# Will this change to a Trainium2 kernel pass its check?

The kernel runs 3 model parts in a row (ditl, mixerb, mamba370) on the 8 cores of one Trainium2 chip. It is written with Tile and Bass and kept as a source tree under src/, which a build step joins into one file. The check builds it, runs it in the instruction-level simulator with the race detector on, and compares the outputs with a reference. The source before the change passes.

## The change

~~~diff
--- a/src/common/consts.py
+++ b/src/common/consts.py
@@ -1,7 +1,7 @@
 import numpy as np
 from concourse import mybir
 ALU = mybir.AluOpType
-NEVER = -1e30
+NEVER = -(2.0**100)
 EPSILONS = (1e-6, 1e-5)
 def dram(nc):
     return nc.inline_tensor(np.eye(256, dtype=np.float32), name="const_eye")
--- a/src/common/memory_map.py
+++ b/src/common/memory_map.py
@@ -98,6 +98,7 @@
 _put("y0_rows_a", [128, 2, 1024], BF16, "fin", "end")
 _put("ht", [128, 2, 768], BF16, "tok0", "tok1", at=BUFFERS["w_mod_a"][0])
 _put("u", [128, 3, 768], BF16, "tok0", "tok1")
+_put("tu_root", [128, 2, 384], BF16, "tok0", "tok1")
 _put("x1m", [128, 2, 768], BF16, "tok0", "sum1")
 _put("xc", [128, 2, 768], BF16, "chan0", "chan1")
 _put("hidm", [128, 3, 256], BF16, "chan0", "chan1")
--- a/src/common/mlp.py
+++ b/src/common/mlp.py
@@ -1,23 +1,23 @@
 from concourse import mybir
 ACTF = mybir.ActivationFunctionType
 N = 256
-def up_gelu(prog, sec, w, tiles, hid, bias, banks, ready=None, free=()):
+def up_gelu(prog, sec, w, tiles, hid, bias, banks, ready=None):
     nc, pe, act = prog.nc, prog.pe, prog.act
     outs = [prog.banks.f32(banks[m])[:, 0:N] for m in range(hid.shape[1])]
-    last, done = len(tiles) - 1, {}
+    order = [k for k, _ in ready] if ready else list(range(len(tiles)))
+    done = {}
     def step(m, k):
-        inst = nc.tensor.matmul(outs[m], w[:, k, m * 128 : (m + 1) * 128], tiles[k], start=k == 0, stop=k == last)
-        if k == last:
+        inst = nc.tensor.matmul(outs[m], w[:, k, m * 128 : (m + 1) * 128], tiles[k], start=k == order[0], stop=k == order[-1])
+        if k == order[-1]:
             done[m] = pe.up(inst)
     if ready:
-        for k in range(last + 1):
-            pe.after(ready[k])
+        for k, mark in ready:
+            pe.after(mark)
             for m in range(len(outs)):
-                pe.after(free[m] if k == 0 and m < len(free) else None)
                 step(m, k)
     else:
         for m in range(len(outs)):
-            for k in range(last + 1):
+            for k in range(len(tiles)):
                 step(m, k)
     made = []
     for m, out in enumerate(outs):
--- a/src/mixerb/channel_mix.py
+++ b/src/mixerb/channel_mix.py
@@ -5,7 +5,7 @@
     sb = prog.sb
     hc, hid = sb("hc"), sb("hidm")
     bias = sb("col_b")[:, B_UP[block] : B_UP[block] + 3]
-    made = up_gelu(prog, sec, sb(f"cu{block}"), [hc[:, ft, :] for ft in range(FT)], hid, bias, UP_BANKS, ready, (None, None, copied[0]))
+    made = up_gelu(prog, sec, sb(f"cu{block}"), [hc[:, ft, :] for ft in range(FT)], hid, bias, UP_BANKS, ready)
     down_parts(prog, sec, sb(f"cd{block}"), hid, sb(f"partm{block}"), made, DOWN, free=(copied[0], copied[1], None, made[0]))
     idle.table(prog, "exp")
     sec.hold(prog.pe, hc)
--- a/src/mixerb/channel_norm.py
+++ b/src/mixerb/channel_norm.py
@@ -1,49 +1,50 @@
 from concourse import mybir
 from src.common import idle
-from src.common.norms import inverse_root, root_and_shift, stats_from
-from src.mixerb.config import B_C, B_TD, EPS, FT, G_C, HALF, MEAN, RSTD, SHIFT, TURN_BANKS, VAR, WARM_BANK, X1_PAIRS
+from src.common.norms import inverse_root, stats_from
+from src.mixerb.config import B_C, B_TD, EPS, G_C, HALF, MEAN, RSTD, TURN_BANKS, VAR, WARM_BANK, X1_PAIRS
 ALU, ACTF = mybir.AluOpType, mybir.ActivationFunctionType
+ORDER = (4, 5, 0, 1, 2, 3)
 def normalize(prog, sec, block, mixed):
     nc, sb, banks = prog.nc, prog.sb, prog.banks
     pe, act, dve = prog.pe, prog.act, prog.dve
     x1, xc, hc, st, col = sb("x1m"), sb("xc"), sb("hc"), sb("stat3"), sb("col_b")
     wide = [banks.wide(p, HALF) for p in X1_PAIRS]
     halves = lambda t, j: t[:, j, :].rearrange("p (n f) -> p n f", n=2)
-    stats = []
+    rooted = []
     for j in range(2):
+        s = st[:, j, :]
         dve.after(mixed[j])
-        stats.append(stats_from(prog, [wide[j][:, 0, :], wide[j][:, 1, :]], st[:, j, :]))
-        if j == 0:
-            s = st[:, 0, :]
-            root = inverse_root(prog, s[:, RSTD : RSTD + 1], s[:, VAR : VAR + 1], EPS, stats[0])
-    shift = root_and_shift(prog, st[:, 1, :], EPS)
-    dve.after(root)
-    normed = [dve.up(nc.vector.tensor_scalar(halves(xc, 0), wide[0], s[:, MEAN : MEAN + 1], s[:, RSTD : RSTD + 1], ALU.subtract, ALU.mult))]
-    td_bias = [col[:, B_TD[block] + j : B_TD[block] + j + 1] for j in range(2)]
-    copied = [dve.up(nc.vector.tensor_scalar(halves(x1, 0), wide[0], td_bias[0], None, ALU.add))]
-    s = st[:, 1, :]
-    act.after(shift)
-    normed.append(act.up(nc.scalar.activation(halves(xc, 1), wide[1], ACTF.Identity, bias=s[:, SHIFT : SHIFT + 1], scale=s[:, RSTD : RSTD + 1])))
+        m = stats_from(prog, [wide[j][:, 0, :], wide[j][:, 1, :]], s)
+        rooted.append(inverse_root(prog, s[:, RSTD : RSTD + 1], s[:, VAR : VAR + 1], EPS, m))
     idle.table(prog, "gelu")
     idle.keep_warm(prog, sec, WARM_BANK, 14)
+    place = lambda ft: (TURN_BANKS[ft // 4], ft % 4 * 256)
     for j in range(2):
-        pe.after(normed[j])
-        for ft in range(FT):
-            c = ft % 3 * 256 + j * 128
-            inst = nc.tensor.transpose(banks.b16(TURN_BANKS[ft // 3])[:, c : c + 128], xc[:, j, ft * 128 : (ft + 1) * 128], sb("ident")[:])
-            if ft == 2:
-                half = pe.up(inst)
-        whole = pe.up(inst)
-    made = []
-    for ft in range(FT):
-        src = banks.b16(TURN_BANKS[ft // 3])[:, ft % 3 * 256 : (ft % 3 + 1) * 256]
-        gain, bias = col[:, G_C[block] + ft : G_C[block] + ft + 1], col[:, B_C[block] + ft : B_C[block] + ft + 1]
-        dve.after(half if ft == 0 else whole if ft == 3 else None)
-        made.append(dve.up(nc.vector.tensor_scalar(hc[:, ft, :], src, gain, bias, ALU.mult, ALU.add)))
-    dve.after(normed[1])
-    copied.append(dve.up(nc.vector.tensor_scalar(halves(x1, 1), wide[1], td_bias[1], None, ALU.add)))
+        s = st[:, j, :]
+        dve.after(rooted[j])
+        pe.after(dve.up(nc.vector.tensor_scalar(halves(xc, j), wide[j], s[:, MEAN : MEAN + 1], s[:, RSTD : RSTD + 1], ALU.subtract, ALU.mult)))
+        for ft in ORDER:
+            bank, c = place(ft)
+            inst = nc.tensor.transpose(banks.b16(bank)[:, c + j * 128 : c + (j + 1) * 128], xc[:, j, ft * 128 : (ft + 1) * 128], sb("ident")[:])
+            if ft == ORDER[1]:
+                on_act = pe.up(inst)
+        turned = pe.up(inst)
+    act.after(on_act)
+    dve.after(turned)
+    made = {}
+    for ft in ORDER:
+        bank, c = place(ft)
+        src, scale, shift = banks.b16(bank)[:, c : c + 256], col[:, G_C[block] + ft : G_C[block] + ft + 1], col[:, B_C[block] + ft : B_C[block] + ft + 1]
+        if ft >= 4:
+            made[ft] = act.up(nc.scalar.activation(hc[:, ft, :], src, ACTF.Identity, bias=shift, scale=scale))
+        else:
+            made[ft] = dve.up(nc.vector.tensor_scalar(hc[:, ft, :], src, scale, shift, ALU.mult, ALU.add))
+    copied = []
+    for j in range(2):
+        bias = col[:, B_TD[block] + j : B_TD[block] + j + 1]
+        copied.append(dve.up(nc.vector.tensor_scalar(halves(x1, j), wide[j], bias, None, ALU.add)))
     sec.hold(pe, xc, sb("ident"))
     sec.hold(dve, xc, hc, col, x1, st, *banks.pairs)
-    sec.hold(act, xc, st, sb("eps"), *banks.pairs)
-    return made, copied
+    sec.hold(act, hc, col, st, sb("eps"), banks.pair(TURN_BANKS[0] // 2))
+    return [(ft, made[ft]) for ft in (0, 4, 1, 2, 5, 3)], copied
 
--- a/src/mixerb/config.py
+++ b/src/mixerb/config.py
@@ -9,6 +9,6 @@
 ROW_BANKS, X1_PAIRS, TURN_BANKS = (6, 7), (3, 0), (2, 3)
 WARM_ROWS = 0
 WARM_BANK = 4
-UP_BANKS, SUM_BANK = (4, 5, 6), 2
+UP_BANKS, SUM_BANK = (4, 5, 3), 2
 DOWN = ((7, (0, 1)), (0, (2, 3)), (1, (4,)), (4, (5,)))
 
--- a/src/mixerb/plan.py
+++ b/src/mixerb/plan.py
@@ -1,9 +1,9 @@
 from src.mixerb import channel_mix, channel_norm, sums, token_mix, token_norm
 def mix(prog, block, every):
     with prog.section(f"block{block}") as sec:
-        ready, read = token_norm.normalize(prog, sec, block, every)
+        ready, scaled = token_norm.normalize(prog, sec, block, every)
         token_mix.mix_bias(prog, sec, block)
-        mixed = token_mix.mix(prog, sec, block, every, ready, read)
+        mixed = token_mix.mix(prog, sec, block, every, ready, scaled)
         normed, copied = channel_norm.normalize(prog, sec, block, mixed)
         channel_mix.run(prog, sec, block, normed, copied)
     prog.exchange.scatter(f"partm{block}", prog.sb(f"partm{block}"))
--- a/src/mixerb/token_mix.py
+++ b/src/mixerb/token_mix.py
@@ -11,21 +11,20 @@
             for n in range(2):
                 nc.tensor.matmul(prog.banks.wide(m, HALF)[:, n, :], tu[:, j, m * 128 : (m + 1) * 128], bias[:, n * HALF : (n + 1) * HALF],
                                  start=j == 0, stop=False)
-def mix(prog, sec, block, every, ready, read):
+def mix(prog, sec, block, every, ready, scaled):
     nc, sb, banks = prog.nc, prog.sb, prog.banks
     pe, act = prog.pe, prog.act
-    h, u, tu, td = sb("ht"), sb("u"), sb(f"tu{block}"), sb(f"td{block}")
+    h, u, tu, td = sb("ht"), sb("u"), sb("tu_root"), sb(f"td{block}")
     sec.hold(pe, h, tu, td, u, every, sb("ident"))
     made = []
     up = lambda j, m, n: nc.tensor.matmul(banks.wide(m, HALF)[:, n, :], tu[:, j, m * 128 : (m + 1) * 128], h[:, j, n * HALF : (n + 1) * HALF],
                                           start=False, stop=j == 1)
-    pe.after(ready[0])
+    pe.after(ready[0], scaled)
     for m in range(3):
         for n in range(2):
             up(0, m, n)
-    pe.after(*read)
+    pe.after(ready[1])
     residual(prog, every, 0)
-    pe.after(ready[1])
     for m in range(3):
         up(1, m, 0)
         act.after(pe.up(up(1, m, 1)))
--- a/src/mixerb/token_norm.py
+++ b/src/mixerb/token_norm.py
@@ -3,30 +3,27 @@
 from src.common.norms import inverse_root, stats_from
 from src.common.store import turn_tile
 from src.mixerb.config import EPS, FT, HALF, MEAN, ROW_BANKS, RSTD, VAR, WARM_ROWS
-ALU = mybir.AluOpType
+ALU, ACTF = mybir.AluOpType, mybir.ActivationFunctionType
 D = FT * 128
 def normalize(prog, sec, block, every):
-    nc, sb, pe, dve = prog.nc, prog.sb, prog.pe, prog.dve
+    nc, sb, pe, act, dve = prog.nc, prog.sb, prog.pe, prog.act, prog.dve
     st, h, gain = sb("stat3"), sb("ht"), sb(f"g_t{block}")
     x = [prog.banks.b16(b)[:, 0:D] for b in ROW_BANKS]
     idle.keep_warm(prog, sec, WARM_ROWS, 10)
     turned = [pe.up(turn_tile(prog, prog.banks.b16(ROW_BANKS[j]), [every], j)) for j in range(2)]
-    rooted = []
+    ready = []
     for j in range(2):
         s = st[:, j, :]
         dve.after(turned[j])
         m = stats_from(prog, [x[j][:, 0:HALF], x[j][:, HALF:D]], s)
-        rooted.append(inverse_root(prog, s[:, RSTD : RSTD + 1], s[:, VAR : VAR + 1], EPS, m))
+        dve.after(m)
+        ready.append(dve.up(nc.vector.scalar_tensor_tensor(h[:, j, :], x[j], s[:, MEAN : MEAN + 1], gain[:], ALU.subtract, ALU.mult)))
+        act.after(inverse_root(prog, s[:, RSTD : RSTD + 1], s[:, VAR : VAR + 1], EPS, m))
+        scaled = act.up(nc.scalar.activation(sb("tu_root")[:, j, :], sb(f"tu{block}")[:, j, :], ACTF.Copy, scale=s[:, RSTD : RSTD + 1]))
     idle.table(prog, "gelu")
-    read, ready = [], []
-    for j in range(2):
-        s = st[:, j, :]
-        dve.after(rooted[j])
-        read.append(dve.up(nc.vector.tensor_scalar(h[:, j, :], x[j], s[:, MEAN : MEAN + 1], s[:, RSTD : RSTD + 1], ALU.subtract, ALU.mult)))
-        dve.after(read[j])
-        ready.append(dve.up(nc.vector.tensor_tensor(h[:, j, :], h[:, j, :], gain[:], ALU.mult)))
+    sec.hold(act, sb(f"tu{block}"), sb("tu_root"))
     sec.hold(pe, every, sb("ident"))
-    sec.hold(prog.act, st, sb("eps"))
+    sec.hold(act, st, sb("eps"))
     sec.hold(dve, st, h, gain)
-    return ready, read
+    return ready, scaled
 
~~~

## Review

The diff moves UP_BANKS from bank 6 to bank 3, while TURN_BANKS (2, 3) and X1_PAIRS (3, 0) stay, so PSUM sharing is the first concern. Which lines in src/ name these bank constants or define the bank accessors f32, b16, wide and pair?

~~~text
$ grep -rnE '_BANKS?\b|X1_PAIRS|WARM_ROWS|DOWN\b|def (f32|b16|wide|pair|pairs)|class .*Bank|banks\.(pair|wide|f32|b16)' src
src/ditl/norm1.py:7:WARM_BANK, COLUMN_BANK = 4, 7
src/ditl/norm1.py:25:        idle.keep_warm(prog, sec, WARM_BANK, 6)
src/ditl/norm1.py:31:                inst = nc.tensor.transpose(prog.banks.b16(ft // 2)[:, c : c + 128], xh[:, j, ft * 128 : (ft + 1) * 128], sb("ident")[:])
src/ditl/norm1.py:33:                idle.keep_warm(prog, sec, WARM_BANK, 3)
src/ditl/norm1.py:35:                consts.turn_columns(prog, sec, "a", COLUMN_BANK)
src/ditl/norm1.py:38:        sec.free(pe.up(inst), xh, sb("ident"), prog.banks.pair(0), prog.banks.pair(1))
src/ditl/proj.py:8:BANKS, WARM_BANK = (0, 1), 5
src/ditl/proj.py:19:            out = prog.banks.f32(BANKS[b])
src/ditl/proj.py:27:            att = prog.banks.f32(BANKS[b])[:, 0:128].rearrange("p (f t) -> p f t", f=4)
src/ditl/proj.py:33:        sec.free(ready, prog.banks.pair(0))
src/ditl/proj.py:35:            idle.keep_warm(prog, sec, WARM_BANK, 5)
src/ditl/proj.py:37:        idle.keep_warm(prog, sec, WARM_BANK, 2 if half == "b" else 4)
src/ditl/mix.py:3:O_BANKS, T_BANK = (4, 5), 6
src/ditl/mix.py:13:        out = prog.banks.f32(O_BANKS[tile % 2])
src/ditl/mix.py:37:        turned = prog.banks.b16(T_BANK)[:, 0:128]
src/ditl/mod.py:4:BANK, COND_BANK = 6, 4
src/ditl/mod.py:8:    w, cond, mine, ps = sb("w_mod_" + part), sb("cond"), sb("mod_mine_" + part), prog.banks.f32(BANK)
src/ditl/mod.py:12:        row, col = sb("cond_in"), prog.banks.f32(COND_BANK)[:, 0:1]
src/ditl/mod.py:17:        sec.free(m, prog.banks.pair(COND_BANK // 2))
src/ditl/mod.py:26:    sec.free(m, mine, prog.banks.pair(BANK // 2))
src/ditl/fold.py:9:    out = prog.banks.f32(BANK)[:, 0:4]
src/ditl/fold.py:17:        sec.free(m, bias, shift, prog.banks.pair(BANK // 2))
src/ditl/own.py:9:    xo, xoT, bank = sb("xo"), sb("xoT"), prog.banks.b16(BANK)
src/ditl/finish.py:8:BANK, ROW_BANKS = 0, (6, 7)
src/ditl/finish.py:12:    out = prog.banks.f32(BANK)[:, 0 : FT * OWN]
src/ditl/finish.py:19:        sec.free(m, prog.banks.pair(BANK // 2))
src/ditl/finish.py:27:        turn_rows(prog, sec, parts, rows, ROW_BANKS, (prog.act, prog.dve))
src/ditl/attention.py:4:S_BANKS, PT_BANKS = (0, 1, 2), (3, 7)
src/ditl/attention.py:20:            prob, bank = sb(f"prob{u % 4}"), banks.b16(PT_BANKS[u % 2])
src/ditl/attention.py:40:        sec.hold(act, *banks.pairs)
src/ditl/attention.py:41:        sec.hold(dve, banks.pair(1), banks.pair(3), banks.pair(2))
src/ditl/attention.py:46:    scores, neg_max = prog.banks.f32(S_BANKS[u % 3]), st[:, NEG_MAX + u : NEG_MAX + u + 1]
src/ditl/ffn.py:7:UP_BANKS, DOWN = (0, 1, 2, 3), ((4, (0, 1)), (5, (2, 3)), (6, (4, 5)), (7, (6, 7)))
src/ditl/ffn.py:12:        up_gelu(prog, sec, sb("w_up"), [h2[:, :, ft, :] for ft in range(FT)], hid, sb("b_up")[:], UP_BANKS)
src/ditl/ffn.py:21:        down_parts(prog, sec, sb("w_dn"), hid, sb("part_" + half), None, DOWN)
src/ditl/qkv.py:6:Q_BANK, K_BANK, V_BANK = 4, 7, 6
src/ditl/qkv.py:7:WARM_BANK = 5
src/ditl/qkv.py:19:            src = banks.b16(ft // 2)[:, ft % 2 * 512 : (ft % 2 + 1) * 512]
src/ditl/qkv.py:26:        sec.free(made[3], banks.pair(0))
src/ditl/qkv.py:27:        sec.free(made[1], banks.pair(0))
(143 lines in all)
~~~

The list stopped at 40 of 143 lines before src/mixerb, and did not show the accessor definitions. The diff uses banks.wide and banks.pair inside prog.banks. Which lines of src/common name banks, hold, free and section, and where are they defined?

~~~text
$ grep -rnE 'def |class |banks' src/common
src/common/idle.py:2:def table(prog, name):
src/common/idle.py:4:def keep_warm(prog, sec, bank, n):
src/common/idle.py:6:        inst = prog.nc.tensor.matmul(prog.banks.f32(bank), prog.sb("ident")[:], prog.sb("zeros")[:], start=True, stop=True)
src/common/idle.py:7:    sec.free(prog.pe.up(inst), prog.sb("zeros"), prog.sb("ident"), prog.banks.pair(bank // 2))
src/common/arena.py:4:def _bytes(shape, dtype):
src/common/arena.py:9:def check_plan():
src/common/arena.py:16:class Arena:
src/common/arena.py:17:    def __init__(self, nc):
src/common/arena.py:26:    def __getitem__(self, name):
src/common/banks.py:4:class Banks:
src/common/banks.py:5:    def __init__(self, nc):
src/common/banks.py:7:    def pair(self, i):
src/common/banks.py:9:    def f32(self, bank):
src/common/banks.py:11:    def b16(self, bank):
src/common/banks.py:13:    def wide(self, i, cols):
src/common/stream.py:2:class Queue:
src/common/stream.py:3:    def __init__(self, tc, name, engine):
src/common/stream.py:8:class Stream:
src/common/stream.py:9:    def __init__(self, prog):
src/common/stream.py:13:    def run(self, name, loads, queue="sp", after=None):
src/common/lanes.py:3:class Lane:
src/common/lanes.py:4:    def __init__(self, tc, name, engine):
src/common/lanes.py:7:    def up(self, inst):
src/common/lanes.py:11:    def after(self, *marks):
src/common/lanes.py:15:class Section:
src/common/lanes.py:16:    def __init__(self, prog, name):
src/common/lanes.py:18:    def __enter__(self):
src/common/lanes.py:24:    def free(self, mark, *tensors):
src/common/lanes.py:26:    def hold(self, lane, *tensors):
src/common/lanes.py:28:    def loaded(self, sem, count, *tensors):
src/common/lanes.py:30:    def __exit__(self, kind, value, trace):
src/common/lanes.py:38:def make_lanes(tc):
src/common/mlp.py:4:def up_gelu(prog, sec, w, tiles, hid, bias, banks, ready=None, free=()):
src/common/mlp.py:6:    outs = [prog.banks.f32(banks[m])[:, 0:N] for m in range(hid.shape[1])]
src/common/mlp.py:8:    def step(m, k):
src/common/mlp.py:27:    for i, pair in enumerate(sorted({b // 2 for b in banks})):
src/common/mlp.py:28:        last = max(m for m in range(len(made)) if banks[m] // 2 == pair)
src/common/mlp.py:29:        sec.free(made[last], prog.banks.pair(pair))
src/common/mlp.py:31:def down_parts(prog, sec, w, hid, part, made, groups, whole=None, free=()):
src/common/mlp.py:39:            out = prog.banks.f32(bank)
(96 lines in all)
~~~

The grep placed class Banks in src/common/banks.py at lines 4 to 13, and showed up_gelu freeing pairs at mlp.py:27-29. The diff's UP_BANKS and banks.pair calls go through Banks. How large is each bank view, and which two banks form each pair?

~~~text
$ cat -n src/common/banks.py | sed -n '1,30p'
1	from concourse import mybir
2	F32, BF16 = mybir.dt.float32, mybir.dt.bfloat16
3	WORDS = 512
4	class Banks:
5	    def __init__(self, nc):
6	        self.pairs = [nc.alloc_psum_tensor(f"pair{i}", [128, 2 * WORDS], F32) for i in range(4)]
7	    def pair(self, i):
8	        return self.pairs[i]
9	    def f32(self, bank):
10	        return self.pairs[bank // 2][:, bank % 2 * WORDS : (bank % 2 + 1) * WORDS]
11	    def b16(self, bank):
12	        return self.f32(bank).bitcast(BF16)
13	    def wide(self, i, cols):
14	        return self.pairs[i][:].rearrange("p (b c) -> p b c", b=2)[:, :, :cols]
~~~

The grep placed Lane, Section and make_lanes in src/common/lanes.py at lines 3 to 38. The diff changes which lanes are held and which marks are waited on. What do up, after, free and hold do, and what does the section exit order?

~~~text
$ cat -n src/common/lanes.py | sed -n '1,60p'
1	from concourse import mybir
2	ENGINES = ("pe", "act", "dve", "pool")
3	class Lane:
4	    def __init__(self, tc, name, engine):
5	        self.name, self.eng, self.n = name, engine, 0
6	        self.sem = tc.alloc_semaphore("lane_" + name)
7	    def up(self, inst):
8	        inst.then_inc(self.sem, 1)
9	        self.n += 1
10	        return (self, self.n)
11	    def after(self, *marks):
12	        for m in marks:
13	            if m is not None:
14	                self.eng.wait_ge(m[0].sem, m[1])
15	class Section:
16	    def __init__(self, prog, name):
17	        self.prog, self.name, self.done, self.held = prog, name, {}, []
18	    def __enter__(self):
19	        for lane in self.prog.lanes:
20	            lane.n = 0
21	        self.guard = self.prog.tc.tile_critical(name=self.name, done=self.done)
22	        self.guard.__enter__()
23	        return self
24	    def free(self, mark, *tensors):
25	        self.done.setdefault((mark[0].sem, mark[1]), []).extend(t[:] for t in tensors)
26	    def hold(self, lane, *tensors):
27	        self.held.append((lane, tensors))
28	    def loaded(self, sem, count, *tensors):
29	        self.done.setdefault((sem, count), []).extend(t[:] for t in tensors)
30	    def __exit__(self, kind, value, trace):
31	        if kind is None:
32	            for lane, tensors in [h for h in self.held if h[0].n]:
33	                self.free((lane, lane.n), *tensors)
34	            for lane in self.prog.lanes:
35	                if lane.n:
36	                    self.done.setdefault((lane.sem, lane.n), [])
37	        return self.guard.__exit__(kind, value, trace)
38	def make_lanes(tc):
39	    nc = tc.nc
40	    return [Lane(tc, n, e) for n, e in zip(ENGINES, (nc.tensor, nc.scalar, nc.vector, nc.gpsimd))]
~~~

Bank b is half of pair b // 2 (banks.py:10), so UP_BANKS[2] = 3 starts where b16(3) holds turns 4 and 5; Lane.after is a bare wait and holds apply at section end (lanes.py:14, 33). Hazards: bank 3 overwrite, lost read and copied waits, tu_root placement, root handoffs. How does src/common/mlp.py order and free its banks?

~~~text
$ cat -n src/common/mlp.py | sed -n '1,60p'
1	from concourse import mybir
2	ACTF = mybir.ActivationFunctionType
3	N = 256
4	def up_gelu(prog, sec, w, tiles, hid, bias, banks, ready=None, free=()):
5	    nc, pe, act = prog.nc, prog.pe, prog.act
6	    outs = [prog.banks.f32(banks[m])[:, 0:N] for m in range(hid.shape[1])]
7	    last, done = len(tiles) - 1, {}
8	    def step(m, k):
9	        inst = nc.tensor.matmul(outs[m], w[:, k, m * 128 : (m + 1) * 128], tiles[k], start=k == 0, stop=k == last)
10	        if k == last:
11	            done[m] = pe.up(inst)
12	    if ready:
13	        for k in range(last + 1):
14	            pe.after(ready[k])
15	            for m in range(len(outs)):
16	                pe.after(free[m] if k == 0 and m < len(free) else None)
17	                step(m, k)
18	    else:
19	        for m in range(len(outs)):
20	            for k in range(last + 1):
21	                step(m, k)
22	    made = []
23	    for m, out in enumerate(outs):
24	        act.after(done[m])
25	        made.append(act.up(nc.scalar.activation(hid[:, m, :], out, ACTF.Gelu_apprx_tanh, bias=bias[:, m : m + 1])))
26	    sec.hold(pe, w)
27	    for i, pair in enumerate(sorted({b // 2 for b in banks})):
28	        last = max(m for m in range(len(made)) if banks[m] // 2 == pair)
29	        sec.free(made[last], prog.banks.pair(pair))
30	    return made
31	def down_parts(prog, sec, w, hid, part, made, groups, whole=None, free=()):
32	    nc, pe, act, dve = prog.nc, prog.pe, prog.act, prog.dve
33	    last = hid.shape[1] - 1
34	    for m in range(last + 1):
35	        pe.after(made[m] if made else None)
36	        for i, (bank, tiles) in enumerate(groups):
37	            if m == 0 and i < len(free):
38	                pe.after(free[i])
39	            out = prog.banks.f32(bank)
40	            for k, ft in enumerate(tiles):
41	                inst = nc.tensor.matmul(out[:, k * N : (k + 1) * N], w[:, m, ft * 128 : (ft + 1) * 128], hid[:, m, :],
42	                                        start=m == 0 and k == 0, stop=m == last, skip_group_check=True)
43	            if m < last:
44	                continue
45	            ready = pe.up(inst)
46	            src = out[:, 0 : len(tiles) * N].rearrange("p (f r t) -> p f r t", f=len(tiles), r=8)
47	            dst = part[:, :, tiles[0] : tiles[-1] + 1, :].rearrange("p r f t -> p f r t")
48	            lane = (dve, act)[i % 2]
49	            lane.after(ready)
50	            lane.up(nc.vector.tensor_copy(dst, src) if lane is dve else nc.scalar.copy(dst, src))
51	            sec.hold(lane, prog.banks.pair(bank // 2), whole or part)
52	    sec.hold(pe, w, hid)
53	def add_up(prog, out, parts, begun=False):
54	    nc, pe = prog.nc, prog.pe
55	    for s in range(8):
56	        inst = nc.tensor.matmul(out, prog.sb("ident")[:], parts[:, s], start=s == 0 and not begun, stop=s == 7, skip_group_check=begun)
57	    return pe.up(inst)
~~~

The previous view of lanes.py showed marks as lane counts that are reset on section entry (lines 19-20). The diff hands scaled to token_mix.mix in place of read, beside ready. Which matmuls in src/mixerb/token_mix.py follow those waits, into which pairs, and which engine reads those pairs?

~~~text
$ cat -n src/mixerb/token_mix.py | sed -n '1,65p'
1	from concourse import mybir
2	from src.common import idle
3	from src.mixerb.config import B_TU, HALF, X1_PAIRS
4	ACTF = mybir.ActivationFunctionType
5	def mix_bias(prog, sec, block):
6	    nc, sb, pe = prog.nc, prog.sb, prog.pe
7	    tu, bias = sb(f"tu{block}"), sb(f"b_t{block}")
8	    sec.hold(pe, tu, bias)
9	    for m in range(3):
10	        for j in range(2):
11	            for n in range(2):
12	                nc.tensor.matmul(prog.banks.wide(m, HALF)[:, n, :], tu[:, j, m * 128 : (m + 1) * 128], bias[:, n * HALF : (n + 1) * HALF],
13	                                 start=j == 0, stop=False)
14	def mix(prog, sec, block, every, ready, read):
15	    nc, sb, banks = prog.nc, prog.sb, prog.banks
16	    pe, act = prog.pe, prog.act
17	    h, u, tu, td = sb("ht"), sb("u"), sb(f"tu{block}"), sb(f"td{block}")
18	    sec.hold(pe, h, tu, td, u, every, sb("ident"))
19	    made = []
20	    up = lambda j, m, n: nc.tensor.matmul(banks.wide(m, HALF)[:, n, :], tu[:, j, m * 128 : (m + 1) * 128], h[:, j, n * HALF : (n + 1) * HALF],
21	                                          start=False, stop=j == 1)
22	    pe.after(ready[0])
23	    for m in range(3):
24	        for n in range(2):
25	            up(0, m, n)
26	    pe.after(*read)
27	    residual(prog, every, 0)
28	    pe.after(ready[1])
29	    for m in range(3):
30	        up(1, m, 0)
31	        act.after(pe.up(up(1, m, 1)))
32	        b = B_TU[block] + m
33	        made.append(act.up(nc.scalar.activation(u[:, m, :].rearrange("p (n f) -> p n f", n=2), banks.wide(m, HALF), ACTF.Gelu_apprx_tanh,
34	                                                bias=sb("col_b")[:, b : b + 1])))
35	    idle.table(prog, "exp")
36	    sec.hold(act, sb("col_b"), u)
37	    pe.after(made[0])
38	    residual(prog, every, 1)
39	    parts = [(j, n, banks.wide(X1_PAIRS[j], HALF)[:, n, :]) for j in range(2) for n in range(2)]
40	    mixed = []
41	    for m in range(3):
42	        pe.after(made[m])
43	        for j, n, out in parts:
44	            inst = nc.tensor.matmul(out, td[:, m, j * 128 : (j + 1) * 128], u[:, m, n * HALF : (n + 1) * HALF], start=False, stop=m == 2,
45	                                    skip_group_check=True)
46	            if m == 2 and n == 1:
47	                mixed.append(pe.up(inst))
48	    return mixed
49	def residual(prog, every, j):
50	    for n in range(2):
51	        out = prog.banks.wide(X1_PAIRS[j], HALF)[:, n, :]
52	        for ft in range(3):
53	            for q in range(4):
54	                prog.nc.tensor.matmul(out[32 * q : 32 * q + 32, ft * 128 : (ft + 1) * 128], every[:, 4 * j + q, 3 * n + ft, :], prog.sb("ident")[:],
55	                                      start=ft == 0, stop=False, skip_group_check=True)
~~~

The lane code leaves open which engine inverse_root ends on, and the diff waits on its mark from ACT and DVE alike. Which lines of src/common/norms.py define stats_from and inverse_root, on which engines, with which waits and increments?

~~~text
$ grep -rnE . src/common/norms.py
1:from concourse import mybir
2:ALU, ACTF = mybir.AluOpType, mybir.ActivationFunctionType
3:def stats_from(prog, chunks, stat):
4:    nc, dve = prog.nc, prog.dve
5:    for i, x in enumerate(chunks):
6:        m = dve.up(nc.vector.bn_stats(stat[:, 6 * i : 6 * i + 6], x))
7:    dve.after(m)
8:    return dve.up(nc.vector.bn_aggr(stat[:, 12:14], stat[:, 0 : 6 * len(chunks)]))
9:def root_and_shift(prog, stat, eps):
10:    nc, dve, act = prog.nc, prog.dve, prog.act
11:    aggregated = (dve, dve.n)
12:    dve.after(aggregated)
13:    m = dve.up(nc.vector.tensor_scalar(stat[:, 15:16], stat[:, 12:13], -1.0, None, ALU.mult))
14:    act.after(inverse_root(prog, stat[:, 14:15], stat[:, 13:14], eps, aggregated), m)
15:    return act.up(nc.scalar.activation(stat[:, 16:17], stat[:, 15:16], ACTF.Copy, scale=stat[:, 14:15]))
16:def inverse_root(prog, out, x, eps, *ready, scale=1.0):
17:    nc, act = prog.nc, prog.act
18:    act.after(*ready)
19:    act.after(act.up(nc.scalar.activation(out, x, ACTF.Ln, bias=prog.eps(eps, out.shape[0]), scale=scale)))
20:    return act.up(nc.scalar.activation(out, out, ACTF.Exp, scale=-0.5))
~~~

The banks and lanes files did not show how SBUF is laid out. The diff adds tu_root from tok0 to tok1 with no fixed address. Where does src/common/memory_map.py place tensors, how does _put choose an address, and what is the order of the phase names?

~~~text
$ grep -rnE 'def |BUFFERS|PHASES|ORDER|LIMIT|SIZE|assert|tok0|tok1|sum1|w_mod_a|for |at =|top|raise' src/common/memory_map.py
2:ORDER = (
4:    "tok0", "chan0", "sum0", "tok1", "chan1", "sum1",
7:PHASE = {name: i for i, name in enumerate(ORDER)}
10:BUFFERS = {}
11:_at = {"next": 0}
12:def _put(name, shape, dtype, born, dies, at=None):
14:    for d in shape[1:]:
17:    BUFFERS[name] = (off, shape, dtype, PHASE[born], PHASE[dies])
30:_put("rms_row", [1, 1, 32], F32, "sum1", "sum1")
54:_put("w_mod_a", [128, 2048], BF16, "boot", "mod", at=11_776)
62:for _i in range(2):
63:    _put(f"g_t{_i}", [128, 768], BF16, "boot", "sum1")
64:    _put(f"b_t{_i}", [128, 768], BF16, "boot", "sum1")
65:    _put(f"tu{_i}", [128, 2, 384], BF16, "boot", "sum1")
66:    _put(f"td{_i}", [128, 3, 256], BF16, "boot", "sum1")
67:    _put(f"cu{_i}", [128, 6, 384], BF16, "boot", "sum1")
68:    _put(f"cd{_i}", [128, 3, 768], BF16, "boot", "sum1")
71:for _i in range(4):
78:for _i in range(4):
80:for _i in range(4):
82:for _i in range(2):
86:for _h in "ba":
88:    _put("x1_" + _h, [128, 8, 32], F32, "proj", "sum1")
94:for _h in "ba":
96:    _put("part_" + _h, [128, 8, 8, 32], BF16, "ffn", "tok1")
97:_put("y0_rows_b", [128, 2, 1024], BF16, "fin", "tok1", at=BUFFERS["hT"][0])
99:_put("ht", [128, 2, 768], BF16, "tok0", "tok1", at=BUFFERS["w_mod_a"][0])
100:_put("u", [128, 3, 768], BF16, "tok0", "tok1")
101:_put("x1m", [128, 2, 768], BF16, "tok0", "sum1")
104:_put("hc", [128, 6, 256], BF16, "chan0", "chan1", at=BUFFERS["prob0"][0])
105:for _i in range(2):
108:_put("y1", [128, 6, 32], BF16, "sum1", "end")
109:_put("y1_rows", [128, 2, 768], BF16, "min", "end", at=BUFFERS["prob0"][0])
110:_put("stat3", [128, 2, 20], F32, "tok0", "chan1", at=BUFFERS["stat1"][0])
111:_put("uc", [128, 4, 256], BF16, "min", "mixing", at=BUFFERS["w_o"][0])
116:for _n in ("dt_pre", "dt_low", "dt", "a", "neg_run"):
124:for _n in ("m2", "m2g", "sqm"):
130:for _n in ("00", "01", "10", "11"):
131:    _put("y2_rows" + _n, [128, 512], BF16, "end", "end", at=BUFFERS["w_o"][0] if _n == "00" else None)
134:for _h in "ba":
~~~

The grep put ht at the address of w_mod_a, 11,776, and u right after it, so tu_root shifts x1m and its followers. mlp.py:16 shows the removed free wait guarding output m, and norms.py:20 ends the root on ACT. How does _put advance?

~~~text
$ cat -n src/common/memory_map.py | sed -n '1,62p'
1	from concourse import mybir
2	ORDER = (
3	    "boot", "mod", "norm1", "qkv", "attn", "proj", "ffn", "fin",
4	    "tok0", "chan0", "sum0", "tok1", "chan1", "sum1",
5	    "min", "mixing", "mout", "msum", "end",
6	)
7	PHASE = {name: i for i, name in enumerate(ORDER)}
8	F32, BF16 = mybir.dt.float32, mybir.dt.bfloat16
9	SLAB = 212_000
10	BUFFERS = {}
11	_at = {"next": 0}
12	def _put(name, shape, dtype, born, dies, at=None):
13	    size = 4 if dtype == F32 else 2
14	    for d in shape[1:]:
15	        size *= d
16	    off = _at["next"] if at is None else at
17	    BUFFERS[name] = (off, shape, dtype, PHASE[born], PHASE[dies])
18	    _at["next"] = off + size + -size % 32
19	    return _at["next"]
20	_put("ident", [128, 128], BF16, "boot", "end", at=0)
21	_put("zeros", [128, 512], BF16, "boot", "end")
22	_put("steps", [128, 384], BF16, "boot", "end")
23	_put("mask3", [128, 384], BF16, "boot", "end")
24	_put("ones", [128, 128], BF16, "boot", "end")
25	_put("pick32", [128, 2, 32], F32, "boot", "boot")
26	_put("pick", [128, 2, 32], BF16, "boot", "end")
27	_put("b_v", [1, 128], BF16, "boot", "qkv")
28	_put("one", [1, 1], F32, "boot", "end")
29	_put("one_row", [1, 128], F32, "boot", "end")
30	_put("rms_row", [1, 1, 32], F32, "sum1", "sum1")
31	_put("ones_row", [1, 512], BF16, "boot", "end")
32	_put("vec_a", [22, 128], BF16, "boot", "attn")
33	_put("vec_m", [48, 128], BF16, "boot", "mod")
34	_put("vec_b", [78, 128], BF16, "boot", "attn")
35	_put("col_a", [128, 22], F32, "boot", "end")
36	_put("col_m", [128, 48], F32, "boot", "qkv")
37	_put("col_b", [128, 78], F32, "boot", "end")
38	_put("eps", [128, 2], F32, "boot", "end")
39	_put("heads", [128, 12], BF16, "boot", "end")
40	_put("skip", [128, 4], F32, "boot", "end")
41	_put("cond_in", [1, 128], BF16, "boot", "mod")
42	_put("cond", [128, 1], BF16, "mod", "mod")
43	_put("mod_mine_a", [128, 16], F32, "mod", "mod")
44	_put("mod_mine_b", [128, 32], F32, "mod", "mod")
45	_put("mod", [128, 48], F32, "norm1", "end")
46	_put("stat1", [128, 4, 20], F32, "norm1", "norm1")
47	_put("gated", [128, 2, 8], F32, "norm1", "end")
48	_put("shift2", [128, 8], BF16, "proj", "proj")
49	_put("b_up", [128, 4], F32, "proj", "ffn")
50	_put("cen", [128, 8, 32], F32, "proj", "end")
51	_put("sq", [128, 8, 32], BF16, "proj", "end")
52	_put("root", [128, 32], F32, "proj", "end")
53	_put("stat2", [128, 64], F32, "attn", "attn")
54	_put("w_mod_a", [128, 2048], BF16, "boot", "mod", at=11_776)
55	_put("w_mod_b", [128, 4096], BF16, "boot", "mod")
56	_put("w_q", [128, 8, 128], BF16, "boot", "qkv")
57	_put("w_k", [128, 8, 128], BF16, "boot", "qkv")
58	_put("w_v", [128, 8, 128], BF16, "boot", "qkv")
59	_put("w_o", [128, 8, 1024], BF16, "boot", "proj")
60	_put("w_up", [128, 8, 512], BF16, "boot", "ffn")
61	_put("w_dn", [128, 4, 1024], BF16, "boot", "sum0")
62	for _i in range(2):
~~~

The earlier grep of the map showed only part of the lines near ht and u, and left out the sizes between them and the next fixed address. Which tensors lie after tu_root in src/common/memory_map.py, and over which phases does each live?

~~~text
$ cat -n src/common/memory_map.py | sed -n '63,140p'
63	    _put(f"g_t{_i}", [128, 768], BF16, "boot", "sum1")
64	    _put(f"b_t{_i}", [128, 768], BF16, "boot", "sum1")
65	    _put(f"tu{_i}", [128, 2, 384], BF16, "boot", "sum1")
66	    _put(f"td{_i}", [128, 3, 256], BF16, "boot", "sum1")
67	    _put(f"cu{_i}", [128, 6, 384], BF16, "boot", "sum1")
68	    _put(f"cd{_i}", [128, 3, 768], BF16, "boot", "sum1")
69	_put("w_in", [128, 8, 772], BF16, "boot", "min")
70	_put("w_om", [128, 2, 1024], BF16, "boot", "mout")
71	for _i in range(4):
72	    _x = _put(f"x{_i}", [128, 1024], BF16, "boot", "norm1", at=110_208 if _i == 0 else None)
73	_put("xh", [128, 4, 1024], BF16, "norm1", "norm1")
74	_put("hT", [128, 8, 512], BF16, "norm1", "qkv")
75	_put("qT", [128, 512], BF16, "qkv", "attn")
76	_put("kT", [128, 512], BF16, "qkv", "attn")
77	_put("val", [128, 4, 128], BF16, "qkv", "attn")
78	for _i in range(4):
79	    _put(f"prob{_i}", [128, 512], BF16, "attn", "attn")
80	for _i in range(4):
81	    _put(f"probT{_i}", [128, 4, 128], BF16, "attn", "attn")
82	for _i in range(2):
83	    _put(f"mix{_i}", [128, 128], BF16, "attn", "attn")
84	_put("xo", [64, 1024], BF16, "boot", "norm1")
85	_put("xoT", [128, 8, 64], F32, "norm1", "proj")
86	for _h in "ba":
87	    _put("mixT_" + _h, [128, 8, 32], BF16, "attn", "proj")
88	    _put("x1_" + _h, [128, 8, 32], F32, "proj", "sum1")
89	    _put("x1h_" + _h, [128, 8, 32], BF16, "proj", "proj")
90	    _put("h2_" + _h, [128, 8, 32], BF16, "proj", "ffn")
91	    _put("y0_" + _h, [128, 8, 32], BF16, "fin", "min")
92	_put("diag", [128, 18, 128], BF16, "boot", "mixing")
93	_put("ub", [128, 4, 260], BF16, "boot", "min")
94	for _h in "ba":
95	    _put("hid_" + _h, [128, 4, 256], BF16, "ffn", "sum0", at=_x - 8192 if _h == "b" else None)
96	    _put("part_" + _h, [128, 8, 8, 32], BF16, "ffn", "tok1")
97	_put("y0_rows_b", [128, 2, 1024], BF16, "fin", "tok1", at=BUFFERS["hT"][0])
98	_put("y0_rows_a", [128, 2, 1024], BF16, "fin", "end")
99	_put("ht", [128, 2, 768], BF16, "tok0", "tok1", at=BUFFERS["w_mod_a"][0])
100	_put("u", [128, 3, 768], BF16, "tok0", "tok1")
101	_put("x1m", [128, 2, 768], BF16, "tok0", "sum1")
102	_put("xc", [128, 2, 768], BF16, "chan0", "chan1")
103	_put("hidm", [128, 3, 256], BF16, "chan0", "chan1")
104	_put("hc", [128, 6, 256], BF16, "chan0", "chan1", at=BUFFERS["prob0"][0])
105	for _i in range(2):
106	    _put(f"partm{_i}", [128, 8, 6, 32], BF16, f"chan{_i}", f"sum{_i}")
107	_put("x2_own", [128, 6, 32], BF16, "sum0", "sum0")
108	_put("y1", [128, 6, 32], BF16, "sum1", "end")
109	_put("y1_rows", [128, 2, 768], BF16, "min", "end", at=BUFFERS["prob0"][0])
110	_put("stat3", [128, 2, 20], F32, "tok0", "chan1", at=BUFFERS["stat1"][0])
111	_put("uc", [128, 4, 256], BF16, "min", "mixing", at=BUFFERS["w_o"][0])
112	_put("rst", [128, 256], F32, "min", "min")
113	_put("tok", [128, 2], F32, "min", "min")
114	_put("gu", [128, 2, 256], F32, "min", "min")
115	_put("sg", [128, 2, 256], BF16, "min", "mixing")
116	for _n in ("dt_pre", "dt_low", "dt", "a", "neg_run"):
117	    _put(_n, [128, 2, 4], F32, "min", "mixing")
118	_put("a_parts", [128, 2, 2, 4], BF16, "min", "mixing")
119	_put("rate", [128, 4], F32, "min", "mixing")
120	_put("fade", [128, 4, 384], BF16, "min", "mixing")
121	_put("link", [128, 384], BF16, "min", "mixing")
122	_put("lf", [128, 4, 384], BF16, "mixing", "mixing")
123	_put("vdt", [128, 2, 256], BF16, "mixing", "mixing")
124	for _n in ("m2", "m2g", "sqm"):
125	    _put(_n, [128, 2, 256], BF16, "mixing", "mout")
126	_put("partu", [128, 8, 9, 32], BF16, "mout", "msum")
127	_put("rst2", [128, 32], F32, "msum", "msum")
128	_put("tmp2", [128, 8, 32], F32, "msum", "msum")
129	_put("y2", [128, 8, 32], BF16, "msum", "end")
130	for _n in ("00", "01", "10", "11"):
131	    _put("y2_rows" + _n, [128, 512], BF16, "end", "end", at=BUFFERS["w_o"][0] if _n == "00" else None)
132	_put("mod_all_a", [128, 8, 16], F32, "boot", "end", at=164_864)
133	_put("mod_all_b", [128, 8, 32], F32, "boot", "end")
134	for _h in "ba":
135	    _put("mix_all_" + _h, [128, 8, 32], BF16, "boot", "end")
136	    _put("h2_all_" + _h, [128, 8, 8, 32], BF16, "boot", "end")
137	    _put("part_all_" + _h, [128, 8, 8, 32], BF16, "boot", "end")
138	_put("y0_all_a", [128, 8, 8, 32], BF16, "boot", "end")
139	_put("y0_all_b", [128, 8, 6, 32], BF16, "boot", "end")
140	_put("y0_rest_b", [128, 8, 2, 32], BF16, "boot", "end")
~~~

Those lines answer both: _put advances from the previous end (lines 16-18), and x1m, xc and hidm follow: 11,776+3,072+4,608+1,536+3,072+3,072+1,536 = 28,672, with w_mod_a to w_v below w_o (54-59) dead by tok0. The diff leaves bank 3 to up_gelu after made[0]. Does src/mixerb/channel_mix.py put any other wait before up_gelu?

~~~text
$ grep -rnE . src/mixerb/channel_mix.py
1:from src.common import idle
2:from src.common.mlp import down_parts, up_gelu
3:from src.mixerb.config import B_UP, DOWN, FT, UP_BANKS
4:def run(prog, sec, block, ready, copied):
5:    sb = prog.sb
6:    hc, hid = sb("hc"), sb("hidm")
7:    bias = sb("col_b")[:, B_UP[block] : B_UP[block] + 3]
8:    made = up_gelu(prog, sec, sb(f"cu{block}"), [hc[:, ft, :] for ft in range(FT)], hid, bias, UP_BANKS, ready, (None, None, copied[0]))
9:    down_parts(prog, sec, sb(f"cd{block}"), hid, sb(f"partm{block}"), made, DOWN, free=(copied[0], copied[1], None, made[0]))
10:    idle.table(prog, "exp")
11:    sec.hold(prog.pe, hc)
12:    sec.hold(prog.act, sb("col_b"), hid)
~~~

No other wait stands there: channel_mix.py:6-8 goes straight into up_gelu, so up_gelu's first write of bank 3 follows made[0], a DVE mark, while the changed channel_norm reads turns 4 and 5 of bank 3 on ACT. Which lines of lib/concourse define the race detector, and does it order accesses by semaphores or by simulated time?

~~~text
$ grep -rnE '[Rr]ace.?[Dd]etect|vector.?clock|happens.?before|data race|DataRace|RaceError' lib/concourse
(library or docs, not printed)
~~~

The grep pointed to lib/concourse/race_detector.pyi, class RaceDetector at line 112; the code that decides what orders two accesses was not shown, so ordering by semaphores is only likely. The bank 3 overwrite has no wait on the ACT reads. Does the check report it as a race?

## Verdict

1. Bank 3, the risk that weighs most. TURN_BANKS (2, 3) puts turns 4 and 5 in b16(3), columns 0 to 511 of 2 bytes: bytes 0 to 1023. UP_BANKS[2] becomes 3, and mlp.py:6 takes f32 columns 0 to 255: bytes 0 to 1023 of the same bank (banks.py:9-12).
2. Before, the third output lay in bank 6, and free[2] = copied[0] guarded it (mlp.py:16, channel_mix.py:8). The change drops free.
3. Now ACT reads turns 4 and 5 after on_act. PE waits for made[0], a DVE mark that follows turned, a PE mark; then it runs step(0, 0), step(1, 0), step(2, 0). The last writes bank 3 before PE waits for made[4] or made[5]. channel_mix.py:4-8 adds no wait. Nothing orders the write with either ACT read: it fires.
4. Residual 0 writes pair 3, which holds ROW_BANKS. ready[1] follows both DVE reads on the in-order lane; closed.
5. tu_root: scaled follows both ACT writes, and PE waits for it before up(0). u, tu_root, x1m, xc and hidm end at 28,672, under w_o at 30,208 = 11,776+4,096+8,192+3*2,048; closed.
6. DOWN banks 7, 0 and 4 keep copied[0], copied[1] and made[0] (channel_mix.py:9); closed.
7. Open: the users of NEVER, and the detector's own rule; both weigh less than step 3.

Forecast: data race.

## The check

~~~text
tile_stack_ditl_mixerb_mamba370.py: 50 modules, 1734 lines
E   concourse.bass_interp.WorkerRaceCondition: Worker process crashed during simulation: 1 (exit code 1), 2 (exit code 1), 3 (exit code 1), 4 (exit code 1), 5 (exit code 1), 6 (exit code 1), 7 (exit code 1), 8 (exit code 1)
E   Worker 1 raised bass_rust.PsumBankConflict: PSUM bank conflict (core 0): PE WRITE(pair1) and the earlier Activation READ(pair1) both use PSUM bank 3, partitions 0-31, and nothing orders them: the earlier instruction is Activation instruction #72 and engine PE is only synchronized with Activation instructions through #70. Two engines may not access one 2048-byte PSUM bank within the same 32-partition quadrant at the same time, reads included and whether or not their bytes overlap (here partitions 0-127 on Activation and 0-127 on PE): the bank is one single-ported RAM per partition and the hardware does not arbitrate. On trn2 the NEFF runs to completion and NRT reports TRAINIUM_NC_ERROR_TYPE_PSUM_COLLISION (NRT_EXEC_COMPLETED_WITH_ERR, code 1004), a colliding read can return corrupted data and a colliding Activation or DVE write is mostly dropped; measured for every pairing of a PE write, an Activation read or write and a DVE read or write in one block, clean across quadrants and across banks. Order the two with a semaphore wait, or put them on different banks. (neuron-cc's schedul
E   Prior Instruction I-1644 : ACT Activation out=[dt.bfloat16@timed_kernel/hc_195_set+1280:[[1536, 128], [1, 256]]] in=[dt.bfloat16@pair1_set+1280:[[2048, 128], [1, 256]], dt.float32@timed_kernel/col_b_111_set+11:[[78, 128], [1, 1]], dt.float32@timed_kernel/col_b_111_set+5:[[78, 128], [1, 1]], 0] func=ActivationFunctionType.Identity  update:S[lane_act]++1 layer=timed_kernel
E   Current Instruction I-1654 :  PE Matmult out=[dt.float32@pair1_set+512:[[1024, 128], [1, 256]]] in=[dt.bfloat16@timed_kernel/hc_195_set:[[1536, 128], [1, 256]], dt.bfloat16@timed_kernel/cu0_140_set+256:[[2304, 128], [1, 128]]] start_tensor_calc=True stop_tensor_calc=False tile_size=(128, 128) tile_position=(0, 0)  layer=timed_kernel
E   Prior READ AP: PhysicalAccessPattern(ap=[[2048, 128], [1, 256]], offset=1280, dtype=dt.bfloat16, dynamic_ap_info=None, memref='pair1', memsetref='pair1_set', shape_register=None, bass_ap=None)
E   Current WRITE AP: PhysicalAccessPattern(ap=[[1024, 128], [1, 256]], offset=512, dtype=dt.float32, dynamic_ap_info=None, memref='pair1', memsetref='pair1_set', shape_register=None, bass_ap=None)
E   Prior Instruction Traceback:
E     File "test_sim_stack_ditl_mixerb_mamba370.py", line 1161, in test_tile_stack_ditl_mixerb_mamba370
E       _rtest()
E     File "test_sim_stack_ditl_mixerb_mamba370.py", line 867, in test_tile_stack_ditl_mixerb_mamba370
E       _ret = tile_stack_ditl_mixerb_mamba370_kernel(tc, ins, outs)
E     File "src/main.py:8, in tile_stack_ditl_mixerb_mamba370_kernel
E       schedule__run(tc, ins, outs)
E     File "src/schedule.py:34, in schedule__run
E       mixerb_plan__mix(prog, 0, sb("y0_all_b"))
E     File "src/mixerb/plan.py:7, in mixerb_plan__mix
E       normed, copied = mixerb_channel_norm__normalize(prog, sec, block, mixed)
E     File "src/mixerb/channel_norm.py:39, in mixerb_channel_norm__normalize
E       made[ft] = act.up(nc.scalar.activation(hc[:, ft, :], src, mixerb_channel_norm__ACTF.Identity, bias=shift, scale=scale))
E   Current Instruction Traceback:
E     File "test_sim_stack_ditl_mixerb_mamba370.py", line 1161, in test_tile_stack_ditl_mixerb_mamba370
E       _rtest()
E     File "test_sim_stack_ditl_mixerb_mamba370.py", line 867, in test_tile_stack_ditl_mixerb_mamba370
E       _ret = tile_stack_ditl_mixerb_mamba370_kernel(tc, ins, outs)
E     File "src/main.py:8, in tile_stack_ditl_mixerb_mamba370_kernel
E       schedule__run(tc, ins, outs)
E     File "src/schedule.py:34, in schedule__run
E       mixerb_plan__mix(prog, 0, sb("y0_all_b"))
E     File "src/mixerb/plan.py:8, in mixerb_plan__mix
E       mixerb_channel_mix__run(prog, sec, block, normed, copied)
E     File "src/mixerb/channel_mix.py:8, in mixerb_channel_mix__run
E       made = common_mlp__up_gelu(prog, sec, sb(f"cu{block}"), [hc[:, ft, :] for ft in range(mixerb_config__FT)], hid, bias, mixerb_config__UP_BANKS, ready)
E     File "src/common/mlp.py:17, in common_mlp__up_gelu
E       step(m, k)
E     File "src/common/mlp.py:10, in step
E       inst = nc.tensor.matmul(outs[m], w[:, k, m * 128 : (m + 1) * 128], tiles[k], start=k == order[0], stop=k == order[-1])
E   (The other workers' errors are in this exception's `raised`, and on stderr.)
1 failed
~~~

## Finding the cause

The answer is yes: the check reports a conflict on PSUM bank 3, with ACT instruction 72 reading pair1 and PE ordered with ACT only through 70. The offset 1280 is (2048 + 512) / 2, so turn 5. In the changed src/mixerb/channel_norm.py, which lines set the order of the ACT reads and of the marks that up_gelu waits for?

~~~text
$ cat -n src/mixerb/channel_norm.py | sed -n '1,52p'
1	from concourse import mybir
2	from src.common import idle
3	from src.common.norms import inverse_root, stats_from
4	from src.mixerb.config import B_C, B_TD, EPS, G_C, HALF, MEAN, RSTD, TURN_BANKS, VAR, WARM_BANK, X1_PAIRS
5	ALU, ACTF = mybir.AluOpType, mybir.ActivationFunctionType
6	ORDER = (4, 5, 0, 1, 2, 3)
7	def normalize(prog, sec, block, mixed):
8	    nc, sb, banks = prog.nc, prog.sb, prog.banks
9	    pe, act, dve = prog.pe, prog.act, prog.dve
10	    x1, xc, hc, st, col = sb("x1m"), sb("xc"), sb("hc"), sb("stat3"), sb("col_b")
11	    wide = [banks.wide(p, HALF) for p in X1_PAIRS]
12	    halves = lambda t, j: t[:, j, :].rearrange("p (n f) -> p n f", n=2)
13	    rooted = []
14	    for j in range(2):
15	        s = st[:, j, :]
16	        dve.after(mixed[j])
17	        m = stats_from(prog, [wide[j][:, 0, :], wide[j][:, 1, :]], s)
18	        rooted.append(inverse_root(prog, s[:, RSTD : RSTD + 1], s[:, VAR : VAR + 1], EPS, m))
19	    idle.table(prog, "gelu")
20	    idle.keep_warm(prog, sec, WARM_BANK, 14)
21	    place = lambda ft: (TURN_BANKS[ft // 4], ft % 4 * 256)
22	    for j in range(2):
23	        s = st[:, j, :]
24	        dve.after(rooted[j])
25	        pe.after(dve.up(nc.vector.tensor_scalar(halves(xc, j), wide[j], s[:, MEAN : MEAN + 1], s[:, RSTD : RSTD + 1], ALU.subtract, ALU.mult)))
26	        for ft in ORDER:
27	            bank, c = place(ft)
28	            inst = nc.tensor.transpose(banks.b16(bank)[:, c + j * 128 : c + (j + 1) * 128], xc[:, j, ft * 128 : (ft + 1) * 128], sb("ident")[:])
29	            if ft == ORDER[1]:
30	                on_act = pe.up(inst)
31	        turned = pe.up(inst)
32	    act.after(on_act)
33	    dve.after(turned)
34	    made = {}
35	    for ft in ORDER:
36	        bank, c = place(ft)
37	        src, scale, shift = banks.b16(bank)[:, c : c + 256], col[:, G_C[block] + ft : G_C[block] + ft + 1], col[:, B_C[block] + ft : B_C[block] + ft + 1]
38	        if ft >= 4:
39	            made[ft] = act.up(nc.scalar.activation(hc[:, ft, :], src, ACTF.Identity, bias=shift, scale=scale))
40	        else:
41	            made[ft] = dve.up(nc.vector.tensor_scalar(hc[:, ft, :], src, scale, shift, ALU.mult, ALU.add))
42	    copied = []
43	    for j in range(2):
44	        bias = col[:, B_TD[block] + j : B_TD[block] + j + 1]
45	        copied.append(dve.up(nc.vector.tensor_scalar(halves(x1, j), wide[j], bias, None, ALU.add)))
46	    sec.hold(pe, xc, sb("ident"))
47	    sec.hold(dve, xc, hc, col, x1, st, *banks.pairs)
48	    sec.hold(act, hc, col, st, sb("eps"), banks.pair(TURN_BANKS[0] // 2))
49	    return [(ft, made[ft]) for ft in (0, 4, 1, 2, 5, 3)], copied
~~~

Lines 32-41 answer it: ACT scales and shifts turn 4, then turn 5, from bank 3, while DVE takes turns 0 to 3 from bank 2; line 49 hands made[0] over first. The mark made[5] counts both ACT increments, so leading with it covers both reads. Does the check pass with turns 5 and 4 at the head?

The message names a PSUM conflict in bank 3: a PE matmul writes pair1 from f32 offset 512 while the ACT read of turn 5 (channel_norm.py:39) is unordered with it. UP_BANKS = (4, 5, 3) puts the third output of up_gelu in the bank from which ACT reads turns 4 and 5. The change also dropped the free wait in up_gelu, and channel_norm.py:49 lists the marks as (0, 4, 1, 2, 5, 3). PE therefore waits for made[0], a DVE mark, and issues step(2, 0) into bank 3 before any wait for made[4] or made[5]. The UP_BANKS move set it off together with that order. With 5 first, PE waits for the ACT count that follows both reads before it writes bank 3.

~~~diff
--- a/src/mixerb/channel_norm.py
+++ b/src/mixerb/channel_norm.py
@@ -46,5 +46,5 @@
     sec.hold(pe, xc, sb("ident"))
     sec.hold(dve, xc, hc, col, x1, st, *banks.pairs)
     sec.hold(act, hc, col, st, sb("eps"), banks.pair(TURN_BANKS[0] // 2))
-    return [(ft, made[ft]) for ft in (0, 4, 1, 2, 5, 3)], copied
+    return [(ft, made[ft]) for ft in (5, 4, 0, 1, 2, 3)], copied
 
~~~

The bank 3 conflict should go away, since the first matmul into it follows both ACT reads. The start and stop flags follow the new order through order[0] and order[-1]. The check likely passes; the users of NEVER were not opened and remain the open point.

~~~text
tile_stack_ditl_mixerb_mamba370.py: 50 modules, 1734 lines
Relative error of output 0 in the simulator: 2.345e-03
Relative error of output 1 in the simulator: 5.205e-03
Relative error of output 2 in the simulator: 6.756e-03
1 passed
~~~

## Why

In src/mixerb/config.py the change moves the third output of up_gelu from bank 6 to bank 3, where ACT reads turns 4 and 5. channel_norm.py:49 listed made[0], a DVE mark, first, so PE issued step(2, 0) into bank 3 before waiting for made[4] or made[5]. The failing run reported a PsumBankConflict in bank 3: that PE write against ACT instruction 72, with PE ordered only through 70. Putting 5 and 4 first was the sole edit before the pass; the bank move and the dropped wait on copied[0] were not reverted separately.

In mixerb here, the third output held when its first matmul waited for a mark counted after the section's earlier reads of its bank, and failed when the DVE mark just before it left ACT reads uncovered.

Read before the verdict: src/common/banks.py:1-30, src/common/lanes.py:1-60, src/common/mlp.py:1-60, src/mixerb/token_mix.py:1-65, src/common/memory_map.py:1-62, src/common/memory_map.py:63-140.
